# Will this change to a Trainium2 kernel pass its check?

The kernel runs 3 model parts in a row (stable3, qwenmoe, mobilellm) on the 8 cores of one Trainium2 chip. It is written with Tile and Bass and kept as a source tree under src/, which a build step joins into one file. The check builds it, runs it in the instruction-level simulator with the race detector on, and compares the outputs with a reference. The source before the change passes.

## The change

~~~diff
--- a/src/common/softmax.py
+++ b/src/common/softmax.py
@@ -1,8 +1,7 @@
-from src.common.base import ACT, ALU, AX
-def softmax(cx, out, raw, scores, top):
+from src.common.base import ACT, AX
+def softmax(cx, out, scores, top):
     nc = cx.nc
     nc.vector.reduce_max(top[:, 0:1], scores, AX.X, negate=True)
-    nc.scalar.activation(raw, scores, ACT.Exp, bias=top[:, 0:1], accum_out=top[:, 1:2])
+    nc.scalar.activation(out, scores, ACT.Exp, bias=top[:, 0:1], accum_out=top[:, 1:2])
     nc.vector.reciprocal(top[:, 2:3], top[:, 1:2])
-    nc.vector.tensor_scalar(out, raw, top[:, 2:3], None, ALU.mult)
 
--- a/src/mobilellm/attend.py
+++ b/src/mobilellm/attend.py
@@ -1,6 +1,7 @@
+from src.common.base import ALU
 from src.common.softmax import softmax
-from src.common.base import ALU
-from src.mobilellm.config import B, COUPLES, E, KV, ROWS, S
+from src.common.views import strided
+from src.mobilellm.config import COUPLES, E, GROUPS, ROWS, S, SLOTS
 def scores(cx):
     bank = cx.arena.ps("m.scores")
     for c in range(COUPLES):
@@ -9,34 +10,39 @@
 def softmax_rows(cx):
     a = cx.arena
     cx.m_prob, cx.m_exp, cx.m_top = a.sb("m.prob"), a.sb("m.exp"), a.sb("m.top")
-    softmax(cx, cx.m_prob[:, : S + 1], cx.m_exp[:, : S + 1], cx.m_scores[:, : S + 1], cx.m_top)
+    softmax(cx, cx.m_exp[:, : S + 1], cx.m_scores[:, : S + 1], cx.m_top)
+    exp = cx.m_exp[:, :S].rearrange("r (i p) -> r i p", i=SLOTS).unsqueeze(2).to_broadcast([ROWS, SLOTS, 4, 32])
+    for i in range(0, SLOTS, 3):
+        cx.nc.vector.tensor_scalar(cx.m_prob[:, i : i + 3], exp[:, i : i + 3], cx.m_top[:, 2:3], None, ALU.mult)
 def weights(cx):
     nc, a = cx.nc, cx.arena
-    diag, pT, bank = a.sb("m.diag"), a.sb("m.pT"), a.ps("m.pT")
-    for i in range(2):
-        nc.tensor.transpose(bank[:, i], cx.m_prob[:, 96 * i : 96 * (i + 1)], cx.eye[:ROWS, :ROWS])
-    nc.vector.tensor_scalar(diag[:], cx.eye[:ROWS, :ROWS], cx.m_exp[:, S : S + 1], cx.m_top[:, 2:3], ALU.mult, ALU.mult)
-    nc.vector.tensor_copy(pT[:], bank[:])
-    cx.m_diag, cx.m_pT = diag, pT
+    banks = [a.ps("m.pT3"), a.ps("m.pT1")]
+    for i in range(SLOTS):
+        prob = cx.m_prob[:, i].rearrange("r m p -> r (m p)")
+        nc.tensor.transpose(banks[i // 3][:, i % 3], prob, cx.eye[:ROWS, :ROWS])
+    cx.m_diag = a.sb("m.diag")
+    nc.vector.tensor_scalar(cx.m_top[:, 3:4], cx.m_exp[:, S : S + 1], cx.m_top[:, 2:3], None, ALU.mult)
+    nc.vector.tensor_scalar(cx.m_diag[:], cx.eye[:ROWS, :ROWS], cx.m_top[:, 3:4], None, ALU.mult)
+    for m in range(4):
+        p = slice(32 * m, 32 * m + 32)
+        for k, copy in ((0, nc.vector.tensor_copy), (1, nc.scalar.copy)):
+            out = cx.m_pT[p, 3 * k : 3 * k + 3, :, 3 * m : 3 * m + 3]
+            copy(out, banks[k][p].rearrange("p i (q c) -> p i q c", c=12)[:, :, :, 3 * m : 3 * m + 3])
 def values(cx):
     nc, a = cx.nc, cx.arena
-    bank, pT = a.ps("m.mix"), cx.m_pT
-    raws = [cx.stream[f"m.vals{h}"][:96] for h in range(2)]
-    for half in range(2):
-        out = slice(64 * half, 64 * half + 64)
-        nc.tensor.matmul(bank[out], cx.m_vrows[:], cx.m_diag[:], start=True, stop=False, skip_group_check=True)
-    for b in range(B):
-        for kv in range(KV):
-            out = bank[64:] if kv == 1 else bank[:64]
-            rows, block = slice(9 * b + 3 * kv, 9 * b + 3 * kv + 3), 3 * b + kv
-            for i in range(2):
-                w = raws[block // 18][:, block % 18, E * i : E * (i + 1)]
-                nc.tensor.matmul(out[:, rows], w, pT[:, i, rows], start=False, stop=b == B - 1 and i == 1, skip_group_check=True)
-    cx.stream.retire("m.vals0", "m.vals1")
-    mix = a.sb("m.mix")
-    view = bank[:].rearrange("p (b r) -> p r b", r=9)
-    nc.vector.tensor_copy(mix[:64, 0:3], view[:64, 0:3])
-    nc.vector.tensor_copy(mix[64:, 0:3], view[64:, 3:6])
-    nc.vector.tensor_copy(mix[:64, 3:6], view[:64, 6:9])
-    cx.m_mix = mix
+    bank, vals = a.ps("m.mix"), cx.stream["m.vals"]
+    halves = [bank[:64], bank[64:]]
+    for out in halves:
+        nc.tensor.matmul(out, cx.m_vrows[:], cx.m_diag[:], start=True, stop=False, skip_group_check=True)
+    for q in range(GROUPS):
+        for i in range(SLOTS):
+            for out in halves:
+                last = q == GROUPS - 1 and i == SLOTS - 1
+                w, rows = vals[:, q, E * i : E * (i + 1)], slice(12 * q, 12 * q + 12)
+                nc.tensor.matmul(out[:, rows], w, cx.m_pT[:, i, q], start=False, stop=last, skip_group_check=True)
+    cx.stream.retire("m.vals")
+    cx.m_mix = a.sb("m.mix")
+    for half, n in ((0, 5), (1, 4)):
+        p = slice(64 * half, 64 * half + 64)
+        nc.vector.tensor_copy(cx.m_mix[p, :n], strided(bank[p], half, [[2, n], [9, 12]]))
 
--- a/src/mobilellm/config.py
+++ b/src/mobilellm/config.py
@@ -2,7 +2,8 @@
 J = D // 128
 B, KV, G, E, S = 12, 3, 3, 64, 192
 ROWS = B * KV * G
-COUPLES = 18
+GROUPS, SLOTS = 9, 6
+COUPLES = 20
 Q = KV * G * E
 HID = 3072 // 8
 M = HID // 128
--- a/src/mobilellm/oproj.py
+++ b/src/mobilellm/oproj.py
@@ -4,9 +4,9 @@
     nc, a = cx.nc, cx.arena
     bank, w = a.ps("m.o"), cx.stream["m.wo"]
     for j in range(J):
-        for c in range(6):
-            rows = 128 if c < 3 else 64
-            nc.tensor.matmul(bank[:, j], w[:rows, c, 128 * j : 128 * (j + 1)], cx.m_mix[:rows, c], start=c == 0, stop=c == 5)
+        for c in range(5):
+            rows = 128 if c < 4 else 64
+            nc.tensor.matmul(bank[:, j], w[:rows, c, 128 * j : 128 * (j + 1)], cx.m_mix[:rows, c], start=c == 0, stop=c == 4)
     cx.stream.retire("m.wo")
     cx.x3_part = a.sb("x3.part")
     out = cx.x3_part[:].rearrange("p (j t) -> p j t", t=12)
--- a/src/mobilellm/plan.py
+++ b/src/mobilellm/plan.py
@@ -1,7 +1,7 @@
 from src.common.base import BF, F32, Bank, Buf
 from src.common.exchange import Route
 from src.common.stream import Load, pieces
-from src.mobilellm.config import COUPLES, D, E, G, HID, J, KV, M, Q, ROWS, S, T
+from src.mobilellm.config import COUPLES, D, E, GROUPS, HID, J, KV, M, Q, ROWS, S, SLOTS, T
 BUFFERS = [
     Buf("m.grows", (128,), BF, "s.norm", "prepare", 2 * J),
     Buf("m.g", (2, J), BF, "prepare", "m.mlp"),
@@ -19,11 +19,11 @@
     Buf("m.v", (KV * E,), BF, "m.newvals", "m.newvals", 12),
     Buf("m.vrows", (E,), BF, "m.newvals", "m.values", ROWS),
     Buf("m.top", (4,), F32, "m.softmax", "m.weights", ROWS),
-    Buf("m.exp", (S + 2,), F32, "m.softmax", "m.weights", ROWS),
-    Buf("m.prob", (S + 2,), BF, "m.softmax", "m.weights", ROWS),
+    Buf("m.exp", (S + 2,), BF, "m.softmax", "m.weights", ROWS),
+    Buf("m.prob", (SLOTS, 4, 32), BF, "m.softmax", "m.weights", ROWS),
     Buf("m.diag", (ROWS,), BF, "m.weights", "m.values", ROWS),
-    Buf("m.pT", (2, ROWS), BF, "m.weights", "m.values", 96),
-    Buf("m.mix", (6, 12), BF, "m.values", "m.oproj"),
+    Buf("m.pT", (SLOTS, GROUPS, 12), BF, "prepare", "m.values"),
+    Buf("m.mix", (5, 12), BF, "m.values", "m.oproj"),
     Buf("x3.part", (J * 12,), BF, "m.oproj", "x3"),
     Buf("x3", (J, T), F32, "x3.take", "m.out"),
     Buf("m.xg3", (J, T), BF, "m.mlp", "m.mlp"),
@@ -42,17 +42,18 @@
     Route("y2", "gather", J * 6),
 ]
 BANKS = [
-    Bank("m.kT1", 1, (5, S), BF),
-    Bank("m.kT2", 2, (5, S), BF),
+    Bank("m.kT1", 1, (SLOTS, 128), BF),
+    Bank("m.kT2", 2, (SLOTS, 128), BF),
     Bank("m.stats", 3, (12,)),
     Bank("m.gT", 6, (2 * J,), BF),
     Bank("m.qkv", 2, (9, 12)),
     Bank("m.v", 5, (KV * E,), BF, 12),
-    Bank("m.newk", 1, (2, 12)),
-    Bank("m.rope", 3, (6, 12)),
+    Bank("m.newk", 1, (36,)),
+    Bank("m.rope", 3, (ROWS,)),
     Bank("m.vrows", 5, (E,), F32, ROWS),
     Bank("m.scores", 4, (S + 2,), F32, ROWS),
-    Bank("m.pT", 3, (2, ROWS), BF, 96),
+    Bank("m.pT3", 3, (SLOTS // 2, ROWS), BF),
+    Bank("m.pT1", 1, (SLOTS // 2, ROWS), BF),
     Bank("m.mix", 0, (ROWS,)),
     Bank("m.o", 5, (J, 12)),
     Bank("m.stats3", 3, (T,)),
@@ -65,27 +66,23 @@
 ]
 def _rows(name):
     return lambda ins: ins[f"mobilellm_{name}"][:, :].rearrange("(j p) f -> p j f", p=128)
-def _cache(name, half):
+def _cache(name):
     def source(ins):
-        past = ins[f"mobilellm_{name}_past"][6 * half : 6 * half + 6, :, :, :]
-        return past.rearrange("b k (p i) e -> p (b k) (i e)", i=2)
+        flat = ins[f"mobilellm_{name}_past"][:, :, :, :].rearrange("b k s e -> (b k s e)")
+        return flat.rearrange("(g q f) -> q g f", q=128, f=SLOTS * E)
     return source
-def _o(kv):
-    return lambda ins: ins["mobilellm_w_o"][:, :].rearrange("(k g e) d -> k e g d", k=KV, g=G)[kv]
 def key_loads():
-    for half in range(2):
-        yield Load(f"m.keys{half}", (6 * KV, 2 * E), pieces(96, 6 * KV, 9, _cache("k", half)))
+    yield Load("m.keys", (GROUPS, SLOTS * E), pieces(128, GROUPS, 3, _cache("k")))
 def qkv_loads():
     yield Load("m.q", (J, Q), pieces(128, J, 3, _rows("w_q")))
     yield Load("m.k", (J, KV * E), pieces(128, J, 9, _rows("w_k")))
     yield Load("m.v", (J, KV * E), pieces(128, J, 9, _rows("w_v")))
 def value_loads():
-    for half in range(2):
-        yield Load(f"m.vals{half}", (6 * KV, 2 * E), pieces(96, 6 * KV, 9, _cache("v", half)))
-    yield Load("m.wo", (6, D), [
-        (0, 64, lambda t: t[:, 0:3], _o(0)),
-        (64, 128, lambda t: t[:, 0:3], _o(1)),
-        (0, 64, lambda t: t[:, 3:6], _o(2)),
+    yield Load("m.vals", (GROUPS, SLOTS * E), pieces(128, GROUPS, 3, _cache("v")))
+def out_loads():
+    yield Load("m.wo", (5, D), [
+        *pieces(128, 4, 2, lambda ins: ins["mobilellm_w_o"][0:512, :].rearrange("(c p) d -> p c d", p=128)),
+        (0, 64, lambda t: t[:, 4], lambda ins: ins["mobilellm_w_o"][512:576, :]),
     ])
 def mlp_loads():
     yield Load("m.gate", (J, HID), pieces(128, J, 3, _rows("w_gate")))
--- a/src/mobilellm/prepare.py
+++ b/src/mobilellm/prepare.py
@@ -1,5 +1,5 @@
 from src.common.base import ALU
-from src.mobilellm.config import COUPLES, E, J, KV, ROWS, S, SCALE
+from src.mobilellm.config import E, J, KV, S, SCALE, SLOTS
 def load(cx):
     nc, a = cx.nc, cx.arena
     cx.m_grows, cx.m_cs = a.sb("m.grows"), a.sb("m.cs")
@@ -39,23 +39,20 @@
     cx.m_qblk, cx.m_qkv = cx.arena.sb("m.qblk"), cx.arena.sb("m.qkv")
     nc.gpsimd.memset(cx.m_qblk[:], 0.0)
     nc.gpsimd.memset(cx.m_qkv[64:, 6:9], 0.0)
-def pair(c, half):
-    return 3 * c + half if c < 12 else 3 * (c - 12) + 2 + 18 * half
+    cx.m_pT = cx.arena.sb("m.pT")
+    nc.gpsimd.memset(cx.m_pT[:], 0.0)
 def keys(cx):
     nc, a = cx.nc, cx.arena
-    cx.m_kT = a.sb("m.kT")
-    raws = [cx.stream[f"m.keys{h}"][:96] for h in range(2)]
-    order = [*range(6), *range(6, 18)]
-    for turn, c0 in enumerate(range(0, COUPLES, 3)):
-        group = order[c0 : c0 + 3]
-        bank = a.ps(f"m.kT{1 + turn % 2}")
-        for n, c in enumerate(group):
-            for half in range(2):
-                block = pair(c, half)
-                for i in range(2):
-                    out = bank[64 * half : 64 * half + 64, n, 96 * i : 96 * (i + 1)]
-                    nc.tensor.transpose(out, raws[block // 18][:, block % 18, E * i : E * (i + 1)], cx.eye[:96, :96])
-        copy = nc.scalar.copy if turn % 2 else nc.vector.tensor_copy
-        copy(cx.m_kT[:, group[0] : group[0] + 3, :S], bank[:, :3])
-    cx.stream.retire("m.keys0", "m.keys1")
+    cx.m_kT, raw = a.sb("m.kT"), cx.stream["m.keys"]
+    nc.gpsimd.memset(cx.m_kT[64:, 16:], 0.0)
+    for u in range(5):
+        bank, rows = a.ps(f"m.kT{1 + u % 2}"), 128 if u < 4 else 64
+        for half in range(rows // 64):
+            for i in range(SLOTS):
+                out = bank[64 * half : 64 * half + 64, i]
+                nc.tensor.transpose(out, raw[:, 2 * u + half, E * i : E * (i + 1)], cx.eye[:])
+        out = cx.m_kT[:rows, 4 * u : 4 * u + 4, :S].rearrange("p m (i q) -> p m i q", i=SLOTS)
+        copy = nc.scalar.copy if u % 2 else nc.vector.tensor_copy
+        copy(out, bank[:rows].rearrange("p i (m q) -> p m i q", m=4))
+    cx.stream.retire("m.keys")
 
--- a/src/mobilellm/qkv.py
+++ b/src/mobilellm/qkv.py
@@ -25,33 +25,22 @@
         n = span.stop - span.start
         r = cx.m_r[:rows].unsqueeze(1).to_broadcast([rows, n, 12])
         nc.vector.tensor_tensor(cx.m_qkv[:rows, span], bank[:rows, span], r, ALU.mult)
-TURNS = [
-    (slice(0, 2), 0, slice(0, 3, 2), 0, 0),
-    (slice(0, 1), 1, slice(1, 2), 0, 0),
-    (slice(1, 3), 1, slice(0, 3, 2), 1, 1),
-    (slice(2, 3), 0, slice(1, 2), 1, 1),
-    (slice(3, 7, 3), 0, slice(3, 6, 2), 0, 1),
-    (slice(3, 4), 1, slice(4, 5), 0, 1),
-]
-KEY_TURNS = [(slice(4, 5), 0, slice(0, 1), 0, 0), (slice(4, 5), 1, slice(0, 1), 1, 1), (slice(7, 8), 0, slice(1, 2), 0, 1)]
+QUERY_TURNS = [(slice(0, 4), 0, 0, [[2, 4], [9, 12]]), (slice(0, 4), 1, 1, [[2, 4], [9, 12]]), (slice(6, 7), 0, 8, [[9, 12]])]
+KEY_TURNS = [(slice(4, 5), 0, 0, [[3, 12]]), (slice(4, 5), 1, 1, [[3, 12]]), (slice(7, 8), 0, 2, [[3, 12]])]
 def rotate(cx):
     nc, a = cx.nc, cx.arena
     qbank, kbank = a.ps("m.rope"), a.ps("m.newk")
-    for bank, which, turns in ((kbank, 1, KEY_TURNS), (qbank, 0, TURNS)):
-        for src, half, to, first, last in turns:
-            out = slice(64 * first, 64 * last + 64)
-            w = cx.m_rope[:, which, half, : out.stop - out.start]
-            nc.tensor.matmul(bank[out, to], w, cx.m_qkv[:, src], start=True, stop=True)
-    flat, step = cx.m_qblk[:].rearrange("p c r -> p (c r)"), ROWS + KV * G
-    nc.scalar.copy(cx.m_kT[:, 0:12, S], kbank[:, 0])
+    for bank, which, turns in ((kbank, 1, KEY_TURNS), (qbank, 0, QUERY_TURNS)):
+        for src, half, base, dims in turns:
+            source = cx.m_qkv[:, src] if len(dims) == 2 else cx.m_qkv[:, src.start]
+            nc.tensor.matmul(strided(bank[:], base, dims), cx.m_rope[:, which, half], source, start=True, stop=True)
+    queries = cx.m_qblk[:].rearrange("p c r -> p (c r)")
+    keys, width = cx.m_kT[:].rearrange("p c s -> p (c s)"), S + 2
     for half in range(2):
-        p = slice(64 * half, 64 * half + 64)
-        nc.scalar.copy(cx.m_kT[p, 12:18, S], kbank[p, 1, 6 * half : 6 * half + 6])
-        for base, n, src in (
-            (3 * half, 12, qbank[p, 0:3, :]),
-            (12 * ROWS + 6 + 54 * half, 6, qbank[p, 3:6, 6 * half : 6 * half + 6]),
-        ):
-            nc.vector.tensor_copy(strided(flat[p], base, [[step, n], [1, G]]), src.rearrange("p g b -> p b g"))
+        p, n = slice(64 * half, 64 * half + 64), 5 - half
+        nc.scalar.copy(strided(keys[p], S, [[4 * width, n], [width, 4]]), strided(kbank[p], 4 * half, [[8, n], [1, 4]]))
+        out = strided(queries[p], 12 * half, [[4 * ROWS + 24, n], [ROWS + 3, 4], [1, G]])
+        nc.vector.tensor_copy(out, strided(qbank[p], 12 * half, [[24, n], [3, 4], [1, G]]))
 def new_values(cx):
     nc, a = cx.nc, cx.arena
     vbank, v = a.ps("m.v"), a.sb("m.v")
--- a/src/qwenmoe/plan.py
+++ b/src/qwenmoe/plan.py
@@ -40,7 +40,7 @@
                 def source(ins, name=name, e=e, half=half):
                     w = ins[f"qwenmoe_w_{name}"][e] if e < ROUTED else ins[f"qwenmoe_w_s{name[0]}"][:, :]
                     return w.rearrange("(p j) f -> p j f", j=J)[:, HALF * half : HALF * (half + 1)]
-                yield Load(f"q.{name}{e}{half}", (HALF, F), pieces(128, HALF, 2, source))
+                yield Load(f"q.{name}{e}{half}", (HALF, F), pieces(128, HALF, 4, source))
 def down_loads():
     for e in range(EXPERTS):
         for c, rows in enumerate(ROWS):
--- a/src/schedule.py
+++ b/src/schedule.py
@@ -33,6 +33,7 @@
     yield from m_plan.key_loads()
     yield from m_plan.qkv_loads()
     yield from m_plan.value_loads()
+    yield from m_plan.out_loads()
     yield from m_plan.mlp_loads()
 def start_stream(cx):
     cx.stream = Stream(cx, list(loads()))
--- a/src/stable3/plan.py
+++ b/src/stable3/plan.py
@@ -47,7 +47,7 @@
         for name in ("gate", "up"):
             def source(ins, name=name, k=k):
                 return ins[f"stable3_w_{name}"][:, :].rearrange("(p k) f -> p k f", k=K)[:, k : k + STEP]
-            yield Load(f"s.{name}{k}", (STEP, F), pieces(128, STEP, 1, source))
+            yield Load(f"s.{name}{k}", (STEP, F), pieces(128, STEP, 2, source))
 def down_loads():
     for c in range(CHUNKS):
         rows = 128 if c < FULL else REST
~~~

## Review

The diff rebuilds the mobilellm attention layout: new buffers, banks, load shapes and split sizes. The question for this read is how streamed loads are placed, which queue issues them, and what a retire call releases.

~~~text
$ cat -n src/common/stream.py | sed -n '1,49p'
1	from src.common.arena import RING
2	from src.common.base import BF
3	IN_FLIGHT = 5
4	class Load:
5	    def __init__(self, name, shape, pieces):
6	        self.name, self.shape, self.pieces = name, tuple(shape), list(pieces)
7	    @property
8	    def bytes(self):
9	        n = 2
10	        for d in self.shape:
11	            n *= d
12	        return -(-n // 32) * 32
13	def pieces(rows, total, step, source):
14	    for i in range(0, total, step):
15	        cut = slice(i, min(i + step, total))
16	        yield 0, rows, lambda t, cut=cut: t[:, cut], lambda ins, cut=cut: source(ins)[:, cut]
17	class Stream:
18	    def __init__(self, cx, loads):
19	        self.cx, self.loads, self.tiles = cx, loads, {}
20	        self.sems = [cx.tc.alloc_semaphore(f"stream{i}") for i in range(IN_FLIGHT)]
21	        self.next, self.live, self.head = 0, [], 0
22	        self.advance()
23	    def fits(self, start, size):
24	        return all(start + size <= a or b <= start for a, b, _ in self.live)
25	    def advance(self):
26	        while self.next < len(self.loads):
27	            load = self.loads[self.next]
28	            start = self.head if self.head + load.bytes <= RING else 0
29	            if not self.fits(start, load.bytes):
30	                return
31	            self.live.append((start, start + load.bytes, load.name))
32	            self.head = start + load.bytes
33	            self.tiles[load.name] = self.issue(load, start)
34	            self.next += 1
35	    def issue(self, load, start):
36	        cx, sem = self.cx, self.sems[self.next % IN_FLIGHT]
37	        tile = cx.arena.ring(load.name, load.shape, BF, start)
38	        with cx.tc.tile_critical(done={(sem, 16 * len(load.pieces)): [tile]}, name=f"load {load.name}"):
39	            for lo, hi, view, source in load.pieces:
40	                cx.nc.sync.dma_start(out=view(tile[lo:hi]), in_=source(cx.ins)).then_inc(sem, 16)
41	        return tile
42	    def __getitem__(self, name):
43	        assert name in self.tiles, f"{name} is not loaded yet; live: {[n for _, _, n in self.live]}"
44	        return self.tiles[name]
45	    def retire(self, *names):
46	        for name in names:
47	            del self.tiles[name]
48	        self.live = [x for x in self.live if x[2] not in names]
49	        self.advance()
~~~

The question for this read is the order of stages and of loads, since buffer lifetimes in the plan are named by stage.

~~~text
$ cat -n src/schedule.py | sed -n '1,80p'
1	from contextlib import ExitStack
2	from functools import partial
3	from src.common import consts, tables
4	from src.common.arena import Arena
5	from src.common.exchange import Exchange
6	from src.common.stream import Stream
7	from src.common.warm import warm
8	from src.mobilellm import attend as m_attend
9	from src.mobilellm import mlp as m_mlp
10	from src.mobilellm import oproj as m_oproj
11	from src.mobilellm import output as m_output
12	from src.mobilellm import plan as m_plan
13	from src.mobilellm import prepare as m_prepare
14	from src.mobilellm import qkv as m_qkv
15	from src.qwenmoe import down as q_down
16	from src.qwenmoe import gateup as q_gateup
17	from src.qwenmoe import norm as q_norm
18	from src.qwenmoe import output as q_output
19	from src.qwenmoe import plan as q_plan
20	from src.stable3 import down as s_down
21	from src.stable3 import gateup as s_gateup
22	from src.stable3 import norm as s_norm
23	from src.stable3 import output as s_output
24	from src.stable3 import plan as s_plan
25	class Context:
26	    def __init__(self, tc, ins, outs):
27	        self.tc, self.nc, self.ins, self.outs = tc, tc.nc, ins, outs
28	def loads():
29	    yield from s_plan.gate_up_loads()
30	    yield from s_plan.down_loads()
31	    yield from q_plan.gate_up_loads()
32	    yield from q_plan.down_loads()
33	    yield from m_plan.key_loads()
34	    yield from m_plan.qkv_loads()
35	    yield from m_plan.value_loads()
36	    yield from m_plan.mlp_loads()
37	def start_stream(cx):
38	    cx.stream = Stream(cx, list(loads()))
39	def open_exchange(cx):
40	    cx.exchange = Exchange(cx, cx.stack, ROUTES)
41	ROUTES = [*s_plan.ROUTES, *q_plan.ROUTES, *m_plan.ROUTES]
42	BUFFERS = [*consts.BUFFERS, *s_plan.BUFFERS, *q_plan.BUFFERS, *m_plan.BUFFERS, *(r.buffer() for r in ROUTES)]
43	BANKS = [*consts.BANKS, *s_plan.BANKS, *q_plan.BANKS, *m_plan.BANKS]
44	SCHEDULE = (
45	    ("setup", tables.log_exp, open_exchange, s_norm.load, q_norm.load, consts.setup, start_stream, partial(warm, count=80)),
46	    ("s.norm", s_norm.norm, tables.silu, m_prepare.load, consts.identify),
47	    ("s.gateup", s_gateup.gateup),
48	    ("prepare", s_norm.residual, q_norm.prepare, m_prepare.gains, m_prepare.rope_matrix, m_prepare.picks, tables.log_exp),
49	    ("s.down", s_down.down),
50	    ("x1", s_output.share),
51	    ("q.norm", q_norm.norm, q_gateup.start, partial(q_gateup.matmuls, name="gate", e=0)),
52	    ("q.factors", q_norm.factors, tables.silu),
53	    ("q.gateup0", partial(q_gateup.matmuls, name="up", e=0), partial(q_gateup.unit, e=0)),
54	    ("x1b", s_output.share_rest),
55	    ("q.gateup1", partial(q_gateup.expert, e=1)),
56	    ("q.gateup2", partial(q_gateup.expert, e=2)),
57	    ("s.out", s_output.rows),
58	    ("q.gateup3", partial(q_gateup.expert, e=3), tables.log_exp),
59	    ("q.down", q_down.down),
60	    ("x2", q_output.share),
61	    ("q.keep", q_down.keep, q_output.send_rest),
62	    ("m.keys", m_prepare.keys),
63	    ("x2.take", q_output.take),
64	    ("m.qkv", m_qkv.tokens, m_qkv.project),
65	    ("m.rotate", m_qkv.rotate),
66	    ("m.scores", m_attend.scores),
67	    ("m.newvals", m_qkv.new_values),
68	    ("m.softmax", m_attend.softmax_rows),
69	    ("m.weights", m_attend.weights),
70	    ("m.values", m_attend.values),
71	    ("m.oproj", m_oproj.oproj),
72	    ("x3", m_oproj.share),
73	    ("y1.sum", q_output.sum_rest),
74	    ("x3.take", m_oproj.take),
75	    ("m.mlp", m_mlp.norm, tables.silu, m_output.own, m_mlp.gateup, m_mlp.down),
76	    ("m.out", m_output.share),
77	    ("y1.rows", s_output.rest_rows, q_output.rows),
78	    ("m.sum", m_output.total),
79	    ("m.rows", m_output.rows),
80	    ("end",),
~~~

Stream rotates five semaphores over loads and waits on 16 per piece; m.pT now spans prepare to m.values. The question here is where prepare.py allocates and writes m.qblk, m.qkv, m.kT and m.rope.

~~~text
$ cat -n src/mobilellm/prepare.py | sed -n '1,60p'
1	from src.common.base import ALU
2	from src.mobilellm.config import COUPLES, E, J, KV, ROWS, S, SCALE
3	def load(cx):
4	    nc, a = cx.nc, cx.arena
5	    cx.m_grows, cx.m_cs = a.sb("m.grows"), a.sb("m.cs")
6	    for i, name in enumerate(("mobilellm_g_a", "mobilellm_g_m")):
7	        nc.gpsimd.dma_start(out=cx.m_grows[J * i : J * (i + 1)], in_=cx.ins[name].rearrange("(j p) -> j p", p=128))
8	    for i, name in enumerate(("mobilellm_cos", "mobilellm_sin")):
9	        nc.gpsimd.dma_start(out=cx.m_cs[:, i], in_=cx.ins[name][0:1, :].to_broadcast([128, 32]))
10	def gains(cx):
11	    bank = cx.arena.ps("m.gT")
12	    cx.nc.tensor.transpose(bank[:], cx.m_grows[:], cx.eye[: 2 * J, : 2 * J])
13	    cx.m_g = cx.arena.sb("m.g")
14	    cx.nc.vector.tensor_copy(cx.m_g[:].rearrange("p i j -> p (i j)"), bank[:])
15	def rope_matrix(cx):
16	    nc = cx.nc
17	    cx.m_rope = cx.arena.sb("m.rope")
18	    roll = cx.arena.sb("m.roll")
19	    eye, one, turned = roll[:, 0], roll[:, 1], roll[:, 2]
20	    nc.vector.tensor_tensor(eye, cx.eye[:, :64], cx.eye[:, 64:], ALU.add)
21	    for lo in (0, 32):
22	        to, back = slice(lo, lo + 32), slice(32 - lo, 64 - lo)
23	        nc.vector.tensor_tensor(one[:, to], eye[:, to], cx.m_cs[:, 0], ALU.mult)
24	        nc.vector.tensor_tensor(turned[:, to], eye[:, back], cx.m_cs[:, 1], ALU.mult)
25	        nc.vector.tensor_tensor(one[:, to], one[:, to], turned[:, to], ALU.add if lo else ALU.subtract)
26	    nc.gpsimd.memset(cx.m_rope[:], 0.0)
27	    for which, factor in ((0, SCALE), (1, 1.0)):
28	        for half in range(2):
29	            p = slice(64 * half, 64 * half + 64)
30	            out = cx.m_rope[p, which, half].rearrange("k (d m) -> k d m", d=2)
31	            nc.vector.tensor_scalar(out, one[p].unsqueeze(1).to_broadcast([64, 2, 64]), factor, None, ALU.mult)
32	def picks(cx):
33	    nc = cx.nc
34	    cx.m_pick = cx.arena.sb("m.pick")
35	    nc.gpsimd.memset(cx.m_pick[:], 0.0)
36	    for kv in range(KV):
37	        out = cx.m_pick[:, kv].rearrange("b (c k g) -> b c k g", k=KV, g=3)[:, :, kv]
38	        nc.gpsimd.tensor_copy(out, cx.eye[:12, :12].unsqueeze(2).to_broadcast([12, 12, 3]))
39	    cx.m_qblk, cx.m_qkv = cx.arena.sb("m.qblk"), cx.arena.sb("m.qkv")
40	    nc.gpsimd.memset(cx.m_qblk[:], 0.0)
41	    nc.gpsimd.memset(cx.m_qkv[64:, 6:9], 0.0)
42	def pair(c, half):
43	    return 3 * c + half if c < 12 else 3 * (c - 12) + 2 + 18 * half
44	def keys(cx):
45	    nc, a = cx.nc, cx.arena
46	    cx.m_kT = a.sb("m.kT")
47	    raws = [cx.stream[f"m.keys{h}"][:96] for h in range(2)]
48	    order = [*range(6), *range(6, 18)]
49	    for turn, c0 in enumerate(range(0, COUPLES, 3)):
50	        group = order[c0 : c0 + 3]
51	        bank = a.ps(f"m.kT{1 + turn % 2}")
52	        for n, c in enumerate(group):
53	            for half in range(2):
54	                block = pair(c, half)
55	                for i in range(2):
56	                    out = bank[64 * half : 64 * half + 64, n, 96 * i : 96 * (i + 1)]
57	                    nc.tensor.transpose(out, raws[block // 18][:, block % 18, E * i : E * (i + 1)], cx.eye[:96, :96])
58	        copy = nc.scalar.copy if turn % 2 else nc.vector.tensor_copy
59	        copy(cx.m_kT[:, group[0] : group[0] + 3, :S], bank[:, :3])
60	    cx.stream.retire("m.keys0", "m.keys1")
~~~

The schedule places m.rotate, m.newvals and m.qkv in src/mobilellm/qkv.py. The question here is what rotate, project and new_values read and write before the change.

~~~text
$ cat -n src/mobilellm/qkv.py | sed -n '1,65p'
1	from src.common.base import ACT, ALU
2	from src.common.norms import row_rms
3	from src.common.views import strided
4	from src.mobilellm.config import D, E, G, J, KV, ROWS, S
5	def tokens(cx):
6	    nc, a = cx.nc, cx.arena
7	    cx.m_own, cx.m_xg, cx.m_sq = a.sb("m.own"), a.sb("m.xg"), a.sb("m.sq")
8	    nc.vector.tensor_tensor(cx.m_xg[:], cx.x2[:], cx.m_g[:, 0].unsqueeze(2).to_broadcast([128, J, 12]), ALU.mult)
9	    nc.scalar.activation(cx.m_sq[:], cx.x2[:], ACT.Square)
10	    nc.scalar.copy(cx.m_own[:], cx.x2[:])
11	def _weights(cx, m, j):
12	    name, lo, hi = [*[("q", 128 * i, 128 * i + 128) for i in range(4)], ("k", 0, 128), ("v", 0, 128), ("q", 512, 576), ("k", 128, 192), ("v", 128, 192)][m]
13	    return cx.stream[f"m.{name}"][:, j, lo:hi]
14	def project(cx):
15	    nc, a = cx.nc, cx.arena
16	    bank, cx.m_r = a.ps("m.qkv"), a.sb("m.r")
17	    for m in range(9):
18	        rows = 128 if m < 6 else 64
19	        for j in range(J):
20	            nc.tensor.matmul(bank[:rows, m], _weights(cx, m, j), cx.m_xg[:, j], start=j == 0, stop=j == J - 1)
21	        if m == 0:
22	            row_rms(cx, cx.m_r[:], a.ps("m.stats")[:], cx.m_sq, J, D)
23	    cx.stream.retire("m.q", "m.k", "m.v")
24	    for rows, span in ((128, slice(0, 6)), (64, slice(6, 9))):
25	        n = span.stop - span.start
26	        r = cx.m_r[:rows].unsqueeze(1).to_broadcast([rows, n, 12])
27	        nc.vector.tensor_tensor(cx.m_qkv[:rows, span], bank[:rows, span], r, ALU.mult)
28	TURNS = [
29	    (slice(0, 2), 0, slice(0, 3, 2), 0, 0),
30	    (slice(0, 1), 1, slice(1, 2), 0, 0),
31	    (slice(1, 3), 1, slice(0, 3, 2), 1, 1),
32	    (slice(2, 3), 0, slice(1, 2), 1, 1),
33	    (slice(3, 7, 3), 0, slice(3, 6, 2), 0, 1),
34	    (slice(3, 4), 1, slice(4, 5), 0, 1),
35	]
36	KEY_TURNS = [(slice(4, 5), 0, slice(0, 1), 0, 0), (slice(4, 5), 1, slice(0, 1), 1, 1), (slice(7, 8), 0, slice(1, 2), 0, 1)]
37	def rotate(cx):
38	    nc, a = cx.nc, cx.arena
39	    qbank, kbank = a.ps("m.rope"), a.ps("m.newk")
40	    for bank, which, turns in ((kbank, 1, KEY_TURNS), (qbank, 0, TURNS)):
41	        for src, half, to, first, last in turns:
42	            out = slice(64 * first, 64 * last + 64)
43	            w = cx.m_rope[:, which, half, : out.stop - out.start]
44	            nc.tensor.matmul(bank[out, to], w, cx.m_qkv[:, src], start=True, stop=True)
45	    flat, step = cx.m_qblk[:].rearrange("p c r -> p (c r)"), ROWS + KV * G
46	    nc.scalar.copy(cx.m_kT[:, 0:12, S], kbank[:, 0])
47	    for half in range(2):
48	        p = slice(64 * half, 64 * half + 64)
49	        nc.scalar.copy(cx.m_kT[p, 12:18, S], kbank[p, 1, 6 * half : 6 * half + 6])
50	        for base, n, src in (
51	            (3 * half, 12, qbank[p, 0:3, :]),
52	            (12 * ROWS + 6 + 54 * half, 6, qbank[p, 3:6, 6 * half : 6 * half + 6]),
53	        ):
54	            nc.vector.tensor_copy(strided(flat[p], base, [[step, n], [1, G]]), src.rearrange("p g b -> p b g"))
55	def new_values(cx):
56	    nc, a = cx.nc, cx.arena
57	    vbank, v = a.ps("m.v"), a.sb("m.v")
58	    nc.tensor.transpose(vbank[:, 0:128], cx.m_qkv[:, 5], cx.eye[:])
59	    nc.tensor.transpose(vbank[:, 128:192], cx.m_qkv[:64, 8], cx.eye[:64, :64])
60	    nc.scalar.copy(v[:], vbank[:])
61	    bank = a.ps("m.vrows")
62	    for kv in range(KV):
63	        nc.tensor.matmul(bank[:], cx.m_pick[:, kv], v[:, E * kv : E * (kv + 1)], start=kv == 0, stop=kv == KV - 1)
64	    cx.m_vrows = a.sb("m.vrows")
65	    nc.scalar.copy(cx.m_vrows[:], bank[:])
~~~

The schedule places scores, softmax, weights and values in src/mobilellm/attend.py. The question here is how scores uses m.qblk and m.kT and which columns of m.scores it fills.

~~~text
$ cat -n src/mobilellm/attend.py | sed -n '1,41p'
1	from src.common.softmax import softmax
2	from src.common.base import ALU
3	from src.mobilellm.config import B, COUPLES, E, KV, ROWS, S
4	def scores(cx):
5	    bank = cx.arena.ps("m.scores")
6	    for c in range(COUPLES):
7	        cx.nc.tensor.matmul(bank[:, : S + 1], cx.m_qblk[:, c], cx.m_kT[:, c, : S + 1], start=c == 0, stop=c == COUPLES - 1)
8	    cx.m_scores = bank
9	def softmax_rows(cx):
10	    a = cx.arena
11	    cx.m_prob, cx.m_exp, cx.m_top = a.sb("m.prob"), a.sb("m.exp"), a.sb("m.top")
12	    softmax(cx, cx.m_prob[:, : S + 1], cx.m_exp[:, : S + 1], cx.m_scores[:, : S + 1], cx.m_top)
13	def weights(cx):
14	    nc, a = cx.nc, cx.arena
15	    diag, pT, bank = a.sb("m.diag"), a.sb("m.pT"), a.ps("m.pT")
16	    for i in range(2):
17	        nc.tensor.transpose(bank[:, i], cx.m_prob[:, 96 * i : 96 * (i + 1)], cx.eye[:ROWS, :ROWS])
18	    nc.vector.tensor_scalar(diag[:], cx.eye[:ROWS, :ROWS], cx.m_exp[:, S : S + 1], cx.m_top[:, 2:3], ALU.mult, ALU.mult)
19	    nc.vector.tensor_copy(pT[:], bank[:])
20	    cx.m_diag, cx.m_pT = diag, pT
21	def values(cx):
22	    nc, a = cx.nc, cx.arena
23	    bank, pT = a.ps("m.mix"), cx.m_pT
24	    raws = [cx.stream[f"m.vals{h}"][:96] for h in range(2)]
25	    for half in range(2):
26	        out = slice(64 * half, 64 * half + 64)
27	        nc.tensor.matmul(bank[out], cx.m_vrows[:], cx.m_diag[:], start=True, stop=False, skip_group_check=True)
28	    for b in range(B):
29	        for kv in range(KV):
30	            out = bank[64:] if kv == 1 else bank[:64]
31	            rows, block = slice(9 * b + 3 * kv, 9 * b + 3 * kv + 3), 3 * b + kv
32	            for i in range(2):
33	                w = raws[block // 18][:, block % 18, E * i : E * (i + 1)]
34	                nc.tensor.matmul(out[:, rows], w, pT[:, i, rows], start=False, stop=b == B - 1 and i == 1, skip_group_check=True)
35	    cx.stream.retire("m.vals0", "m.vals1")
36	    mix = a.sb("m.mix")
37	    view = bank[:].rearrange("p (b r) -> p r b", r=9)
38	    nc.vector.tensor_copy(mix[:64, 0:3], view[:64, 0:3])
39	    nc.vector.tensor_copy(mix[64:, 0:3], view[64:, 3:6])
40	    nc.vector.tensor_copy(mix[:64, 3:6], view[:64, 6:9])
41	    cx.m_mix = mix
~~~

The stride helper strided is used with offsets and dims in the new rotate and values code. The question here is how strided is defined.

~~~text
$ grep -rnE 'def strided|ap=|AP\(|^[A-Z][A-Za-z0-9_, ]* = |return ' src/common
src/common/base.py:2:BF = mybir.dt.bfloat16
src/common/base.py:3:F32 = mybir.dt.float32
src/common/base.py:4:ALU = mybir.AluOpType
src/common/base.py:5:ACT = mybir.ActivationFunctionType
src/common/base.py:6:AX = mybir.AxisListType
src/common/base.py:7:ENG = mybir.EngineType
src/common/base.py:8:P = 128
src/common/base.py:9:CORES = 8
src/common/base.py:10:GROUPS = [list(range(CORES))]
src/common/base.py:11:SIZE = {BF: 2, F32: 4}
src/common/base.py:20:        return -(-n // 32) * 32
src/common/arena.py:2:RING = 146 * 1024
src/common/arena.py:3:TOTAL = 206 * 1024
src/common/arena.py:4:BANK = 2048
src/common/arena.py:18:    return where
src/common/arena.py:30:        return f"{name}_{self.made}".replace(".", "_")
src/common/arena.py:33:        return self.sbuf.tile([b.parts, *b.shape], b.dtype, offset=RING + self.where[name], name=self.tag(name))
src/common/arena.py:35:        return self.sbuf.tile([parts, *shape], dtype, offset=offset, name=self.tag(name))
src/common/arena.py:38:        return self.psum.tile([b.parts, *b.shape], b.dtype, offset=b.bank * BANK, name=self.tag(name))
src/common/stream.py:3:IN_FLIGHT = 5
src/common/stream.py:12:        return -(-n // 32) * 32
src/common/stream.py:24:        return all(start + size <= a or b <= start for a, b, _ in self.live)
src/common/stream.py:41:        return tile
src/common/stream.py:44:        return self.tiles[name]
src/common/consts.py:5:EPS = 1e-06
src/common/consts.py:6:BUFFERS = [
src/common/consts.py:12:BANKS = [Bank("warm", 1, (512,))]
src/common/consts.py:16:    return table
src/common/exchange.py:6:        return Buf(self.name, (CORES, self.f), BF, "setup", "end")
src/common/exchange.py:7:WORDS = {
src/common/exchange.py:23:        return dest
src/common/glu.py:3:    return row.unsqueeze(1).to_broadcast(list(like.shape))
src/common/views.py:2:def strided(ap, base, dims):
src/common/views.py:3:    return bass.AP(ap.tensor, ap.offset + base, [list(ap.ap[0]), *dims])
~~~

Grep gave strided (views.py lines 2-3) as a raw AP on ap.tensor. The index algebra of keys, rotate, weights and values is consistent on the read lines. Hazards named: semaphore rotation in stream.py with two fewer loads and new piece counts; PSUM banks 1 and 3 reuse; strided PSUM views; bf16 exp. The question is what docs/ says on done semaphores shared by several criticals.

~~~text
$ grep -rnE 'done=|done semaphore|alloc_semaphore' docs
(library or docs, not printed)
~~~

Grep pointed to docs/trainium-docs/programming-models/02-tile.md lines 118 to 173, where counts of a done semaphore run from section entry and sections may share one. The question is how sharing with loads still in flight is ordered.

~~~text
$ cat -n docs/trainium-docs/programming-models/02-tile.md | sed -n '114,174p'
(library or docs, not printed)
~~~

02-tile.md answered that done counts run from entry and that an increment, unless another core makes it, waits for the count of the section before, so new piece counts stay safe. Rotate writes interleaved columns of its PSUM banks with start=True; keys and values write 64-partition halves of a bank. The question for this search is what docs/ says on row tiles, column tiles and start flags within a bank.

~~~text
$ grep -rnE 'row tile|column tile|PE tile|skip_group_check|zero region|start=True' docs
(library or docs, not printed)
~~~

Docs state that two row tiles collide if they write the same quadrant of a bank unordered, while the start partition of the output picks the column tile; unless a matmul skips it, the group check lets one group be open per bank and quadrant, until its stop. Grep pointed to docs/trainium-docs/memories/02-psum.md lines 124 to 173 on zero regions and the group check. The question is whether closed one-shot groups at interleaved columns and the two open halves in values satisfy those rules.

~~~text
$ cat -n docs/trainium-docs/memories/02-psum.md | sed -n '124,173p'
(library or docs, not printed)
~~~

The question for this search is what docs/trainium-docs/programming-models/02-tile.md says on pool tiles placed with offset and on views built as raw APs.

~~~text
$ grep -rnE 'offset=|bass\.AP|raw AP|reuse.*send|source of a send|overlapping offset' docs/trainium-docs/programming-models/02-tile.md
(library or docs, not printed)
~~~

Line 48 of 02-tile.md and lines 136 to 173 of 02-psum.md answered the placement and PSUM questions: overlapping offset tiles get waits, independent quadrants are allowed, and the new transposes write even aligned runs. How the scheduler tracks raw APs over PSUM was not shown.

## Verdict

1. The change alters attention to 9 groups of 4 blocks on 128 partitions, 18 couples become 20, exp becomes bf16, and piece counts change.
2. Indexing: row 9b+3kv+g equals 3*block+g; keys, queries, m_pT and heads 2c+half agree on the diff's formulas. The upper half of couples 16 to 19 is zeroed in keys; picks zeroes m_qblk and m_pT.
3. Semaphores: done counts run from section entry, and an increment by the core itself waits for the earlier section's count (02-tile.md lines 147, 157), so changed piece counts are safe.
4. PSUM: m.pT3 follows m.rope in bank 3, m.pT1 follows m.newk in bank 1; offset tiles wait (02-tile.md line 48). The halves in values lie in separate quadrants (02-psum.md line 156), and rotate's groups close at once.
5. SBUF: m.pT needs 6*9*12*2=1296 bytes; the full packing was not worked out, likely fits.
6. Open: raw APs over PSUM in rotate, GpSimd order at m.keys, and bf16 rounding; each likely holds, so passes.

Forecast: passes.

## The check

~~~text
tile_stack_stable3_qwenmoe_mobilellm.py: 36 modules, 1089 lines
Relative error of output 0 in the simulator: 3.004e-03
Relative error of output 1 in the simulator: 4.558e-03
Relative error of output 2 in the simulator: 5.935e-03
1 passed
~~~

## What the pass rests on

The check passed with relative errors 3.004e-03, 4.558e-03 and 5.935e-03, so the answer passes held. The weights copies write three of every twelve m.pT columns per partition quadrant. Which lines of the changed prepare.py clear the remaining columns?

~~~text
$ cat -n src/mobilellm/prepare.py | sed -n '36,58p'
36	    for kv in range(KV):
37	        out = cx.m_pick[:, kv].rearrange("b (c k g) -> b c k g", k=KV, g=3)[:, :, kv]
38	        nc.gpsimd.tensor_copy(out, cx.eye[:12, :12].unsqueeze(2).to_broadcast([12, 12, 3]))
39	    cx.m_qblk, cx.m_qkv = cx.arena.sb("m.qblk"), cx.arena.sb("m.qkv")
40	    nc.gpsimd.memset(cx.m_qblk[:], 0.0)
41	    nc.gpsimd.memset(cx.m_qkv[64:, 6:9], 0.0)
42	    cx.m_pT = cx.arena.sb("m.pT")
43	    nc.gpsimd.memset(cx.m_pT[:], 0.0)
44	def keys(cx):
45	    nc, a = cx.nc, cx.arena
46	    cx.m_kT, raw = a.sb("m.kT"), cx.stream["m.keys"]
47	    nc.gpsimd.memset(cx.m_kT[64:, 16:], 0.0)
48	    for u in range(5):
49	        bank, rows = a.ps(f"m.kT{1 + u % 2}"), 128 if u < 4 else 64
50	        for half in range(rows // 64):
51	            for i in range(SLOTS):
52	                out = bank[64 * half : 64 * half + 64, i]
53	                nc.tensor.transpose(out, raw[:, 2 * u + half, E * i : E * (i + 1)], cx.eye[:])
54	        out = cx.m_kT[:rows, 4 * u : 4 * u + 4, :S].rearrange("p m (i q) -> p m i q", i=SLOTS)
55	        copy = nc.scalar.copy if u % 2 else nc.vector.tensor_copy
56	        copy(out, bank[:rows].rearrange("p i (m q) -> p m i q", m=4))
57	    cx.stream.retire("m.keys")
~~~

The question for this search is the complete list of lines in the changed src/ that write or read m_pT, so that no second writer covers the off-block columns.

~~~text
$ grep -rnE 'm_pT|m\.pT' src
src/mobilellm/plan.py:25:    Buf("m.pT", (SLOTS, GROUPS, 12), BF, "prepare", "m.values"),
src/mobilellm/plan.py:55:    Bank("m.pT3", 3, (SLOTS // 2, ROWS), BF),
src/mobilellm/plan.py:56:    Bank("m.pT1", 1, (SLOTS // 2, ROWS), BF),
src/mobilellm/prepare.py:42:    cx.m_pT = cx.arena.sb("m.pT")
src/mobilellm/prepare.py:43:    nc.gpsimd.memset(cx.m_pT[:], 0.0)
src/mobilellm/attend.py:19:    banks = [a.ps("m.pT3"), a.ps("m.pT1")]
src/mobilellm/attend.py:29:            out = cx.m_pT[p, 3 * k : 3 * k + 3, :, 3 * m : 3 * m + 3]
src/mobilellm/attend.py:42:                nc.tensor.matmul(out[:, rows], w, cx.m_pT[:, i, q], start=False, stop=last, skip_group_check=True)
~~~

The printed lines show prepare.py line 43 as the one full clear of m_pT, attend.py line 29 as the view for the partial write and line 42 as the read. Does the matmul of line 42 fail on the off-block columns once that clear is gone?

The memset of prepare.py line 43 writes zero to the columns of m_pT that the copies through the view of attend.py line 29 leave untouched: each 32-partition quadrant receives 3 of every 12 columns. The matmul of attend.py line 42 reads all 12 columns on all 128 partitions, so the other blocks must weigh zero. Without the memset those bytes are unwritten or last written through an earlier tensor, and the simulator should refuse the read with an uninitialized or potentially conflicting message.

~~~diff
--- a/src/mobilellm/prepare.py
+++ b/src/mobilellm/prepare.py
@@ -40,7 +40,6 @@
     nc.gpsimd.memset(cx.m_qblk[:], 0.0)
     nc.gpsimd.memset(cx.m_qkv[64:, 6:9], 0.0)
     cx.m_pT = cx.arena.sb("m.pT")
-    nc.gpsimd.memset(cx.m_pT[:], 0.0)
 def keys(cx):
     nc, a = cx.nc, cx.arena
     cx.m_kT, raw = a.sb("m.kT"), cx.stream["m.keys"]
~~~

The build likely succeeds, and the simulator run should stop at the matmul of attend.py line 42, reporting bytes of m_pT that are uninitialized or potentially conflicting with another tensor.

~~~text
tile_stack_stable3_qwenmoe_mobilellm.py: 36 modules, 1088 lines
E   concourse.bass_interp.WorkerFailure: Worker process crashed during simulation: 1 (exit code 1), 2 (exit code 1), 3 (exit code 1), 4 (exit code 1), 5 (exit code 1), 6 (exit code 1), 7 (exit code 1), 8 (exit code 1)
E   Worker 1 raised RuntimeError: Attempt to read data for sbuf tensor m_pT_87_838 (id: 81) accessed memory that's potentially conflicting with
E     - s_gb_12_119 (debug: Some(OpDebugInfo(OpDebugInfoData { op_name: None, tensorizer_id: None, filename: Some("tile_stack_stable3_qwenmoe_mobilellm.py"), lineno: Some(102), bass_funcname: Some("common_arena__Arena.sb"), kernel_name: Some("test_tile_stack_stable3_qwenmoe_mobilellm:timed_kernel"), 
E    [len(self.mem_ids) = 138]
E   caused by RuntimeError: in instruction I-2124: OpDebugInfo(OpDebugInfoData { op_name: None, tensorizer_id: None, filename: Some("tile_stack_stable3_qwenmoe_mobilellm.py"), lineno: Some(280), bass_funcname: Some("mobilellm_attend__values"), kernel_name: Some("test_tile_stack_stable3_qwenmoe_mobilellm:timed_kernel"), 
E   (The other workers' errors are in this exception's `raised`, and on stderr.)
1 failed
~~~

## Why

In the changed kernel, the copies in weights (src/mobilellm/attend.py, through the view of line 29) write 3 of every 12 columns of m_pT in each 32-partition quadrant, while the matmul in values (line 42) reads all 12 on 128 partitions. The memset in src/mobilellm/prepare.py, line 43, supplies the zeros in the other columns. With only that memset removed, the run failed in values: worker 1 reported a read of m_pT potentially conflicting with s_gb. The runs do not isolate the ring placement, the PSUM bank reuse, the piece counts or the bf16 exp; they show that these passed together. In these runs, the matmuls in values held where every byte of m_pT they read had been written through m_pT, and failed where some had not.

Read before the verdict: src/common/stream.py:1-49, src/schedule.py:1-80, src/mobilellm/prepare.py:1-60, src/mobilellm/qkv.py:1-65, src/mobilellm/attend.py:1-41, docs/trainium-docs/programming-models/02-tile.md:114-174, docs/trainium-docs/memories/02-psum.md:124-173.
